# Will this change to a Trainium2 kernel pass its check?

The kernel runs 3 model parts in a row (switch, bloom560, glmedge) on the 8 cores of one Trainium2 chip. It is written with Tile and Bass and kept as a source tree under src/, which a build step joins into one file. The check builds it, runs it in the instruction-level simulator with the race detector on, and compares the outputs with a reference. The source before the change passes.

## The change

~~~diff
--- a/src/bloom/inputs.py
+++ b/src/bloom/inputs.py
@@ -3,8 +3,9 @@
 from src.common.linear import accumulate
 from src.common.stream import Load, matrix
 BL_LOADS = [
-    Load("bl_wo", "bl.qkv", matrix("bloom560_w_o"), 4),
-    Load("bl_up", "experts", matrix("bloom560_w_up"), 2),
+    Load("bl_wo", "experts", matrix("bloom560_w_o"), 4),
+    Load("bl_up", "experts", matrix("bloom560_w_up"), 2, (0, 6)),
+    Load("bl_up", "bl.qkv", matrix("bloom560_w_up"), 2, (6, 8)),
     Load("bl_down", "bl.qkv", matrix("bloom560_w_down"), 4, (0, 8)),
     Load("bl_down", "bl.proj", matrix("bloom560_w_down"), 4, (8, 16)),
 ]
--- a/src/bloom/plan.py
+++ b/src/bloom/plan.py
@@ -7,7 +7,7 @@
     Slot("bl_tail", (3, KQ, 128), "sw.norm", "sw.proj"),
     Slot("bl_ga", (2, KQ), "sw.norm", "sw.proj"),
     Slot("bl_ba", (2, KQ), "sw.norm", "sw.proj"),
-    Slot("bl_wo", (8, D), "bl.qkv", "bl.proj"),
+    Slot("bl_wo", (8, D), "sw.proj", "bl.proj"),
     Slot("bl_up", (KD, FH), "sw.proj", "bl.up"),
     Slot("bl_down", (KF, D), "bl.qkv", "bl.down"),
     Slot("bl_fold", (2, KQ, 128), "sw.proj", "sw.proj", "f32"),
--- a/src/glm/inputs.py
+++ b/src/glm/inputs.py
@@ -4,7 +4,8 @@
 from src.common.stream import Load, matrix
 from src.glm.config import FC, KH
 GL_LOADS = [
-    Load("gl_gate", "bl.qkv", matrix("glmedge_w_gate"), 4),
+    Load("gl_gate", "bl.qkv", matrix("glmedge_w_gate"), 4, (0, 8)),
+    Load("gl_gate", "bl.up", matrix("glmedge_w_gate"), 4, (8, 16)),
     Load("gl_up", "bl.up", matrix("glmedge_w_up"), 4),
     Load("gl_down", "bl.up", matrix("glmedge_w_down"), 2),
 ]
--- a/src/schedule.py
+++ b/src/schedule.py
@@ -62,9 +62,9 @@
     env.vec.turn(LATE, late, "v_late")
     sw_route.busiest(env, t)
     sw_route.setup(env, t)
-    keep_warm(env, 6)
+    keep_warm(env, 12)
     sw_project.project_out(env, t)
-    first = sw_experts.one_round(env, t, meanwhile=lambda: bl_inputs.fold(env, b))
+    first = sw_experts.one_round(env, t, meanwhile=lambda: (keep_warm(env, 10), bl_inputs.fold(env, b)))
     env.enter("sw.combine")
     bl_inputs.load_rows(env, b)
     sw_combine.more_rounds(env, t)
@@ -82,19 +82,20 @@
     env.enter("bl.attn")
     bl_attend.attend(env, b, meanwhile=rest_of_v)
     bl_attend.swap(env, b)
-    keep_warm(env, 12)
+    keep_warm(env, 20)
     env.enter("bl.proj")
     bl_project.project_out(env, b)
     env.enter("bl.up")
-    bl_mlp.up(env, b, meanwhile=lambda i: i % 4 == 3 and gl_inputs.fold(env, i // 4))
+    bl_mlp.up(env, b, meanwhile=lambda i: i % 2 == 0 and 14 <= i < 30 and gl_inputs.fold(env, (i - 14) // 2))
     env.enter("bl.down")
     bl_mlp.down(env, b, meanwhile=lambda: gl_inputs.fold_rest(env))
 def glm(env):
     b, g = env.b, env.g
     gl_output.clear(env, g)
     env.enter("gl.prep")
+    keep_warm(env, 12)
     gl_prep.prepare(env, b, g)
-    keep_warm(env, 16)
+    keep_warm(env, 26)
     env.enter("gl.hidden")
     gl_hidden.hidden(env, g)
     env.enter("gl.down")
~~~

## Review

The diff lengthens the life of bl_wo and splits loads of bl_up and gl_gate by phase. The schedule hunks come first: in what order do the phases, folds and keep_warm calls run?

~~~text
$ cat -n src/schedule.py | sed -n '40,112p'
40	    sw_inputs.load_attention(env, t)
41	    env.find_core()
42	    env.consts.first()
43	    sw_inputs.load_tables(env, t)
44	    sw_inputs.load_own(env, t)
45	    late = env.vec.load(LATE, "v_late_rows")
46	    env.w.open("start")
47	    sw_qkv.norm(env, t)
48	    sw_qkv.gained_weights(env, t)
49	    env.consts.rest()
50	    sw_attend.prepare(env, t)
51	    bl_inputs.clear_folded(env, b)
52	    bl_inputs.load_folded(env, b)
53	    env.enter("sw.qkv")
54	    sw_qkv.project(env, t)
55	    gl_inputs.load_small(env, g)
56	    bl_inputs.alibi(env, b)
57	    env.enter("sw.attn")
58	    t["v"] = env.sb("sw_v")
59	    sw_attend.attend(env, t, meanwhile=lambda: sw_qkv.values(env, t))
60	    sw_attend.swap(env, t)
61	    env.enter("sw.proj")
62	    env.vec.turn(LATE, late, "v_late")
63	    sw_route.busiest(env, t)
64	    sw_route.setup(env, t)
65	    keep_warm(env, 6)
66	    sw_project.project_out(env, t)
67	    first = sw_experts.one_round(env, t, meanwhile=lambda: bl_inputs.fold(env, b))
68	    env.enter("sw.combine")
69	    bl_inputs.load_rows(env, b)
70	    sw_combine.more_rounds(env, t)
71	    sw_combine.output(env, t, first, bl_norm.watch_first(env, t))
72	def bloom(env):
73	    t, b = env.t, env.b
74	    env.enter("bl.norm")
75	    bl_norm.first_norm(env, t, b)
76	    bl_qkv.share(env, b)
77	    keep_warm(env, 22)
78	    env.enter("bl.qkv")
79	    bl_norm.residual(env, t, b)
80	    rest_of_v = bl_qkv.project(env, b)
81	    sw_combine.publish(env, t)
82	    env.enter("bl.attn")
83	    bl_attend.attend(env, b, meanwhile=rest_of_v)
84	    bl_attend.swap(env, b)
85	    keep_warm(env, 12)
86	    env.enter("bl.proj")
87	    bl_project.project_out(env, b)
88	    env.enter("bl.up")
89	    bl_mlp.up(env, b, meanwhile=lambda i: i % 4 == 3 and gl_inputs.fold(env, i // 4))
90	    env.enter("bl.down")
91	    bl_mlp.down(env, b, meanwhile=lambda: gl_inputs.fold_rest(env))
92	def glm(env):
93	    b, g = env.b, env.g
94	    gl_output.clear(env, g)
95	    env.enter("gl.prep")
96	    gl_prep.prepare(env, b, g)
97	    keep_warm(env, 16)
98	    env.enter("gl.hidden")
99	    gl_hidden.hidden(env, g)
100	    env.enter("gl.down")
101	    gl_down.down(env, b, g)
102	    env.enter("gl.out")
103	    gl_output.output(env, g)
~~~

The schedule prints enter calls in order, with one_round at line 67 inside sw.proj and bl_mlp.up at line 89 passing i // 4 to gl_inputs.fold where i % 4 is 3; it opens only "start" by name. Following Load, fold and keep_warm from the diff: where are load groups opened, which lines define fold and keep_warm, and who takes bl_wo, bl_up and gl_gate?

~~~text
$ grep -rnE '\.open\(|def (fold|fold_rest|keep_warm|enter|open|up|matrix|accumulate|one_round)\b|class (Load|Slot)|"(bl_wo|bl_up|gl_gate)"|"experts"' src
src/bloom/inputs.py:6:    Load("bl_wo", "bl.qkv", matrix("bloom560_w_o"), 4),
src/bloom/inputs.py:7:    Load("bl_up", "experts", matrix("bloom560_w_up"), 2),
src/bloom/inputs.py:29:def fold(env, b):
src/bloom/mlp.py:6:def up(env, b, meanwhile):
src/bloom/mlp.py:13:                (env.w["bl_up"][:, k, f * P:(f + 1) * P], b["pair"][who][:, k, :]) for k in range(KD)))
src/bloom/mlp.py:15:                env.w.open("bl.up", first)
src/bloom/project.py:11:            (b["mix_in"][:, c, :], env.w["bl_wo"][:, c, n * 512:(n + 1) * 512]) for c in range(8)))
src/bloom/project.py:13:            env.w.open("bl.proj", first)
src/bloom/plan.py:10:    Slot("bl_wo", (8, D), "bl.qkv", "bl.proj"),
src/bloom/plan.py:11:    Slot("bl_up", (KD, FH), "sw.proj", "bl.up"),
src/bloom/qkv.py:48:                env.w.open("bl.qkv", mm)
src/switch/experts.py:24:                env.w.open("experts", first)
src/switch/experts.py:45:def one_round(env, t, meanwhile=None):
src/switch/inputs.py:9:    Load("sw_down", "experts", matrix("switch_w_down", 0), 3, (6, 12)),
src/schedule.py:46:    env.w.open("start")
src/common/arena.py:10:class Slot:
src/common/arena.py:46:    def enter(self, stage):
src/common/stream.py:7:class Load:
src/common/stream.py:13:def matrix(name, tile=None):
src/common/stream.py:31:    def open(self, window, behind=None):
src/common/env.py:19:    def enter(self, stage):
src/common/linear.py:2:def accumulate(env, out, pairs):
src/common/linear.py:6:def keep_warm(env, turns, bank="mid"):
src/common/attention.py:33:                self.env.w.open(f"{self.layer}.attn", mm)
src/glm/inputs.py:7:    Load("gl_gate", "bl.qkv", matrix("glmedge_w_gate"), 4),
src/glm/inputs.py:14:def fold(env, i):
src/glm/inputs.py:15:    nc, w, gain, k = env.nc, env.w["gl_gate" if i < KH else "gl_up"], env.vec["glmedge_g_m"], i % KH
src/glm/inputs.py:21:def fold_rest(env):
src/glm/plan.py:4:    Slot("gl_gate", (KD, FC), "bl.qkv", "gl.hidden"),
~~~

The grep put Load, matrix and open in src/common/stream.py at lines 7, 13 and 31, the fold of gl_gate at src/glm/inputs.py:14, and windows opened in mlp.py:15, project.py:13, qkv.py:48 and experts.py:24. How does stream.py issue a split Load, on which queues, with what ordering and on which part of the tile?

~~~text
$ cat -n src/common/stream.py | sed -n '1,70p'
1	from dataclasses import dataclass
2	from typing import Callable
3	from src.common.kinds import P
4	from src.common.order import after
5	RING = 6
6	@dataclass
7	class Load:
8	    slot: str
9	    window: str
10	    source: Callable
11	    step: int
12	    part: tuple = (0, None)
13	def matrix(name, tile=None):
14	    def source(env):
15	        w = env.ins[name]
16	        w = w[:, :] if tile is None else w[tile, :, :]
17	        return w.rearrange("(k p) c -> p k c", p=P)
18	    return source
19	class Stream:
20	    def __init__(self, env, loads):
21	        self.env, self.loads, self.tiles, self.turn = env, loads, {}, 0
22	        self.sems = [env.tc.alloc_semaphore(f"stream{i}") for i in range(RING)]
23	    def group(self, tiles, dmas, behind=None):
24	        sem = self.sems[self.turn % RING]
25	        self.turn += 1
26	        with self.env.tc.tile_critical(name="loads", done={(sem, 16 * len(dmas)): tiles}) as section:
27	            for dst, src in dmas:
28	                self.env.nc.sync.dma_start(out=dst, in_=src).then_inc(sem, 16)
29	        if behind is not None:
30	            after(self.env, section, behind)
31	    def open(self, window, behind=None):
32	        for load in self.loads:
33	            if load.window == window:
34	                src = load.source(self.env)
35	                if load.slot not in self.tiles:
36	                    self.tiles[load.slot] = self.env.sb(load.slot)
37	                dst, (first, last) = self.tiles[load.slot], load.part
38	                steps = [slice(k, k + load.step) for k in range(first, last or src.shape[1], load.step)]
39	                self.group([dst], [(dst[:, k, :], src[:, k, :]) for k in steps], behind)
40	    def __getitem__(self, slot):
41	        return self.tiles[slot]
~~~

stream.py issues each Load as one tile_critical group on nc.sync with a ring of RING 6 semaphores, threshold 16 times its dmas, declared for the whole slot tile. From mlp.py:6 and the new lambda i: how far does i run, and where does "bl.up" open relative to meanwhile?

~~~text
$ cat -n src/bloom/mlp.py | sed -n '1,50p'
1	from src.bloom.config import D, KD, KF
2	from src.common.exchange import pair_send
3	from src.common.kinds import ACT, ALU, F32, P
4	from src.common.linear import accumulate, evacuate, halves
5	from src.common.norms import sum_squares
6	def up(env, b, meanwhile):
7	    nc = env.nc
8	    b["hid"] = [env.sb(f"bl_hid{who}") for who in range(2)]
9	    for who in range(2):
10	        for f in range(KF):
11	            ps = env.ps("mid" if f % 2 else "low", [P, P], F32)
12	            first = accumulate(env, ps[:], (
13	                (env.w["bl_up"][:, k, f * P:(f + 1) * P], b["pair"][who][:, k, :]) for k in range(KD)))
14	            if who == 0 and f == KF // 2:
15	                env.w.open("bl.up", first)
16	            nc.scalar.activation(out=b["hid"][who][:, f, :], in_=ps[:], func=ACT.Gelu_apprx_tanh,
17	                                 bias=env.vec["bloom560_b_up"][:, f:f + 1])
18	            meanwhile(who * KF + f)
19	def down(env, b, meanwhile):
20	    nc = env.nc
21	    b["theirs"], b["from"], b["y1"], b["sums"] = (env.sb("bl_" + n) for n in ("theirs", "from", "y1", "sums"))
22	    def share(who, n):
23	        return ((b["hid"][who][:, f, :], env.w["bl_down"][:, f, n * 512:(n + 1) * 512]) for f in range(KF))
24	    def send(ps, n):
25	        evacuate(env, b["theirs"][:, n * 512:(n + 1) * 512], ps[:], "act" if n else "dve")
26	    def keep(ps, n):
27	        part = slice(n * 512, (n + 1) * 512)
28	        nc.vector.tensor_tensor(out=b["y1"][:, part], in0=ps[:], in1=b["x2"][:, part], op=ALU.add)
29	        sum_squares(env, b["sums"][:, n:n + 1], b["y1"][:, part], env.sb("bl_sq")[:])
30	    halves(env, D, lambda ps, n: accumulate(env, ps[:], share(1, n)), send)
31	    pair_send(env, b["from"][:], b["theirs"][:])
32	    meanwhile()
33	    nc.gpsimd.tensor_tensor(out=b["x2"][:], in0=b["x2"][:], in1=b["from"][:], op=ALU.add)
34	    halves(env, D, lambda ps, n: accumulate(env, ps[:], share(0, n)), keep)
~~~

From the ring of six semaphores in stream.py and the Slot class at arena.py:10: which Load and Slot entries exist in src, in which windows and stages, and what are KD, KF, KH, FH, FC, D and KQ, so that turns and bytes can be counted?

~~~text
$ grep -rnE 'Load\(|Slot\(|^[A-Z, ]*\b(KD|KF|KH|FH|FC|D|KQ|P|NF|F)\b[A-Z, ]* = |LOADS|STAGES' src
src/bloom/config.py:1:D = 1024
src/bloom/config.py:2:KD = D // 128
src/bloom/config.py:4:KQ = NEW // 128
src/bloom/config.py:6:F = 4096
src/bloom/config.py:7:FH = F // 2
src/bloom/config.py:8:KF = FH // 128
src/bloom/inputs.py:5:BL_LOADS = [
src/bloom/inputs.py:6:    Load("bl_wo", "bl.qkv", matrix("bloom560_w_o"), 4),
src/bloom/inputs.py:7:    Load("bl_up", "experts", matrix("bloom560_w_up"), 2),
src/bloom/inputs.py:8:    Load("bl_down", "bl.qkv", matrix("bloom560_w_down"), 4, (0, 8)),
src/bloom/inputs.py:9:    Load("bl_down", "bl.proj", matrix("bloom560_w_down"), 4, (8, 16)),
src/bloom/plan.py:4:    Slot("bl_wq", (KQ, 128), "sw.norm", "bl.qkv"),
src/bloom/plan.py:5:    Slot("bl_wk", (KQ, 128), "sw.norm", "bl.qkv"),
src/bloom/plan.py:6:    Slot("bl_wv", (KQ, 128), "sw.norm", "bl.attn"),
src/bloom/plan.py:7:    Slot("bl_tail", (3, KQ, 128), "sw.norm", "sw.proj"),
src/bloom/plan.py:8:    Slot("bl_ga", (2, KQ), "sw.norm", "sw.proj"),
src/bloom/plan.py:9:    Slot("bl_ba", (2, KQ), "sw.norm", "sw.proj"),
src/bloom/plan.py:10:    Slot("bl_wo", (8, D), "bl.qkv", "bl.proj"),
src/bloom/plan.py:11:    Slot("bl_up", (KD, FH), "sw.proj", "bl.up"),
src/bloom/plan.py:12:    Slot("bl_down", (KF, D), "bl.qkv", "bl.down"),
src/bloom/plan.py:13:    Slot("bl_fold", (2, KQ, 128), "sw.proj", "sw.proj", "f32"),
src/bloom/plan.py:14:    Slot("bl_bq", (1,), "sw.proj", "bl.attn", "f32"),
src/bloom/plan.py:15:    Slot("bl_bk", (1,), "sw.proj", "bl.attn", "f32"),
src/bloom/plan.py:16:    Slot("bl_bv", (1,), "sw.proj", "bl.attn", "f32"),
src/bloom/plan.py:17:    Slot("bl_slope_raw", (2,), "sw.qkv", "bl.attn"),
src/bloom/plan.py:18:    Slot("bl_slope", (2,), "sw.qkv", "bl.attn", "f32"),
src/bloom/plan.py:19:    Slot("bl_gap_raw", (SPAN,), "sw.qkv", "sw.attn", "i32"),
src/bloom/plan.py:20:    Slot("bl_bias", (2, SPAN), "sw.qkv", "bl.attn", "f32"),
src/bloom/plan.py:21:    Slot("bl_bo", (D,), "sw.combine", "bl.proj"),
src/bloom/plan.py:22:    Slot("bl_bdown", (D,), "sw.combine", "bl.down"),
src/bloom/plan.py:23:    Slot("bl_x", (D,), "bl.norm", "bl.proj", "f32"),
src/bloom/plan.py:24:    Slot("bl_stats", (4, 6), "sw.combine", "bl.proj", "f32"),
src/bloom/plan.py:25:    Slot("bl_agg", (2,), "sw.combine", "bl.proj", "f32"),
src/bloom/plan.py:26:    Slot("bl_rstd", (1,), "sw.combine", "bl.proj", "f32"),
src/bloom/plan.py:27:    Slot("bl_xh", (D,), "bl.norm", "bl.proj"),
src/bloom/plan.py:28:    Slot("bl_ht", (KQ, 128), "bl.norm", "bl.qkv"),
src/bloom/plan.py:29:    Slot("bl_hall0", (8, 2, 128), "bl.norm", "bl.qkv"),
src/bloom/plan.py:30:    Slot("bl_hall1", (8, 2, 128), "bl.norm", "bl.qkv"),
src/bloom/plan.py:31:    Slot("bl_hall2", (8, 2, 128), "bl.norm", "bl.attn"),
src/bloom/plan.py:32:    *(Slot(f"bl_{name}{n}", (512,), "bl.qkv", "bl.attn") for name in "qk" for n in range(2)),
(159 lines in all)
~~~

mlp.py shows i running to 31 with KF 16 from config.py, and "bl.up" opened at who 0, f 8, so i 8; the list of 159 lines was cut off after src/bloom/plan.py:32, so the ring count is unanswered. Following the fold hunk and glm/inputs.py:14: which rows and engines does fold touch?

~~~text
$ cat -n src/glm/inputs.py | sed -n '1,40p'
1	import concourse.bass as bass
2	from src.common.consts import EXP_LN
3	from src.common.kinds import ALU
4	from src.common.stream import Load, matrix
5	from src.glm.config import FC, KH
6	GL_LOADS = [
7	    Load("gl_gate", "bl.qkv", matrix("glmedge_w_gate"), 4),
8	    Load("gl_up", "bl.up", matrix("glmedge_w_up"), 4),
9	    Load("gl_down", "bl.up", matrix("glmedge_w_down"), 2),
10	]
11	def load_small(env, g):
12	    g["pick"] = env.sb("gl_pick")
13	    env.nc.gpsimd.tensor_copy(out=g["pick"][:], in_=env.consts.odd[:, bass.ds(448 - env.pid * 64, 128)])
14	def fold(env, i):
15	    nc, w, gain, k = env.nc, env.w["gl_gate" if i < KH else "gl_up"], env.vec["glmedge_g_m"], i % KH
16	    tail = env.sb("gl_fold")
17	    nc.scalar.mul(out=tail[:], in_=w[:, k + KH, :], mul=gain[:, k + KH:k + KH + 1])
18	    nc.vector.scalar_tensor_tensor(out=w[:, k, :], in0=w[:, k, :], scalar=gain[:, k:k + 1], in1=tail[:], op0=ALU.mult,
19	                                   op1=ALU.add)
20	    assert FC == 768
21	def fold_rest(env):
22	    for i in range(KH, 2 * KH):
23	        fold(env, i)
24	    env.nc.scalar.preload_act_table_set(EXP_LN)
~~~

fold(i) reads rows k and k+KH of the slot, so each fold of gl_gate needs its second part, opened at i 8 in mlp.py:15 ahead of the first new fold at i 14, if KH is 8 (unread in those lines). From Slot at arena.py:10 and bl_wo now starting in sw.proj: how are slots placed and checked for overlap?

~~~text
$ cat -n src/common/arena.py | sed -n '1,80p'
1	from dataclasses import dataclass
2	from math import prod
3	from concourse import mybir
4	from src.common.kinds import BF16, F32, P
5	SBUF_BYTES = 212_863 // 32 * 32
6	SIZE = {"bf16": 2, "f32": 4, "i32": 4}
7	BANKS = {"wide": (0, 2, 2), "mid": (4, 1, 2), "low": (6, 1, 2)}
8	BANK_BYTES = 2048
9	@dataclass
10	class Slot:
11	    name: str
12	    shape: tuple
13	    first: str
14	    last: str
15	    dtype: str = "bf16"
16	    bufs: int = 1
17	    parts: int = P
18	    @property
19	    def bytes(self):
20	        return -(-prod(self.shape) * SIZE[self.dtype] // 32) * 32
21	def place(slots, order):
22	    at = {stage: i for i, stage in enumerate(order)}
23	    spans = {s.name: (at[s.first], at[s.last]) for s in slots}
24	    assert len(spans) == len(slots), "two slots have one name"
25	    placed, offsets = [], {}
26	    for s in sorted(slots, key=lambda s: (spans[s.name][0] - spans[s.name][1], -s.bytes * s.bufs)):
27	        a, b = spans[s.name]
28	        taken = sorted((o, o + n) for o, n, c, d in placed if c <= b and a <= d)
29	        off = 0
30	        for lo, hi in taken:
31	            if off + s.bytes * s.bufs <= lo:
32	                break
33	            off = max(off, hi)
34	        assert off + s.bytes * s.bufs <= SBUF_BYTES, f"{s.name}: {off} + {s.bytes * s.bufs} bytes do not fit"
35	        placed.append((off, s.bytes * s.bufs, a, b))
36	        offsets[s.name] = off
37	    return offsets
38	class Arena:
39	    def __init__(self, env, slots, order):
40	        self.slots = {s.name: s for s in slots}
41	        self.offsets = place(slots, order)
42	        self.types = {"bf16": BF16, "f32": F32, "i32": mybir.dt.int32}
43	        self.pool = env.stack.enter_context(env.tc.tile_pool(name="arena", bufs=1))
44	        self.banks = env.stack.enter_context(env.tc.psum_pool(name="banks", bufs=1))
45	        self.order, self.now, self.count = list(order), 0, 0
46	    def enter(self, stage):
47	        self.now += 1
48	        assert self.order[self.now - 1] == stage, f"stage {stage} is out of order"
49	    def sbuf(self, name):
50	        s = self.slots[name]
51	        now = self.order[self.now - 1]
52	        live = self.order[self.order.index(s.first):self.order.index(s.last) + 1]
53	        assert now in live, f"{name} lives in {live}, not in {now}"
54	        self.count += 1
55	        return self.pool.tile(
56	            [s.parts, *s.shape], self.types[s.dtype], name=f"{name}_{self.count}", tag=name, bufs=s.bufs,
57	            offset=self.offsets[name])
58	    def psum(self, name, shape, dtype):
59	        first, banks, bufs = BANKS[name]
60	        self.count += 1
61	        assert prod(shape[1:]) * (4 if dtype == F32 else 2) <= banks * BANK_BYTES
62	        return self.banks.tile(
63	            shape, dtype, name=f"{name}_{self.count}", tag=name, bufs=bufs, offset=first * BANK_BYTES,
64	            padded_shape=[P, banks * BANK_BYTES // (4 if dtype == F32 else 2)] if len(shape) == 2 else None)
~~~

arena.py:21-37 shows how slots are placed. From the cut list of slots and loads: which switch loads share the ring of six?

~~~text
$ grep -rnE 'Load\(|Slot\(|^[A-Z]+ = ' src/switch
src/switch/experts.py:5:COLS = EXPERTS * SLOTS
src/switch/experts.py:6:HALF = SLOTS // STACK
src/switch/config.py:1:TOKENS = 1024
src/switch/config.py:2:D = 768
src/switch/config.py:3:KD = D // 128
src/switch/config.py:4:HEADS = 12
src/switch/config.py:5:F = 1536
src/switch/config.py:6:KF = F // 128
src/switch/config.py:7:EXPERTS = 8
src/switch/config.py:8:EPS = 1e-6
src/switch/config.py:9:SLOTS = 32
src/switch/config.py:10:ROUNDS = 4
src/switch/config.py:11:STACK = 2
src/switch/config.py:14:ROW = 2047
src/switch/inputs.py:6:    Load("sw_gate", "start", matrix("switch_w_gate", 0), 2),
src/switch/inputs.py:7:    Load("sw_up", "start", matrix("switch_w_up", 0), 2),
src/switch/inputs.py:8:    Load("sw_down", "start", matrix("switch_w_down", 0), 3, (0, 6)),
src/switch/inputs.py:9:    Load("sw_down", "experts", matrix("switch_w_down", 0), 3, (6, 12)),
src/switch/route.py:3:FAR = 4096.0
src/switch/project.py:5:HALF = D // 2
src/switch/plan.py:5:    Slot("sw_x", (8, D), "sw.norm", "sw.norm"),
src/switch/plan.py:6:    Slot("sw_sq", (D,), "sw.norm", "sw.norm", bufs=2),
src/switch/plan.py:7:    Slot("sw_ss", (2,), "sw.norm", "sw.norm", "f32", bufs=4),
src/switch/plan.py:8:    Slot("sw_xs", (D,), "sw.norm", "sw.norm", bufs=3),
src/switch/plan.py:9:    Slot("sw_ht", (KD, 1024), "sw.norm", "sw.attn"),
src/switch/plan.py:10:    Slot("sw_raw_w", (KD, 192), "sw.norm", "sw.qkv", bufs=3),
src/switch/plan.py:11:    Slot("sw_ga", (KD,), "sw.norm", "sw.norm"),
src/switch/plan.py:12:    Slot("sw_wq", (KD, 128), "sw.norm", "sw.qkv"),
src/switch/plan.py:13:    Slot("sw_wk", (KD, 128), "sw.norm", "sw.qkv"),
src/switch/plan.py:14:    Slot("sw_wv", (KD, 128), "sw.norm", "sw.attn"),
src/switch/plan.py:15:    Slot("sw_bias_a", (BIAS_A,), "sw.norm", "sw.attn"),
src/switch/plan.py:16:    Slot("sw_bias_b", (BIAS_B,), "sw.norm", "sw.attn"),
src/switch/plan.py:17:    Slot("sw_q", (1024,), "sw.qkv", "sw.attn"),
src/switch/plan.py:18:    Slot("sw_qb", (512,), "sw.qkv", "sw.attn"),
src/switch/plan.py:19:    Slot("sw_k", (1024,), "sw.qkv", "sw.attn"),
src/switch/plan.py:20:    Slot("sw_v", (8, 128), "sw.attn", "sw.attn"),
src/switch/plan.py:21:    Slot("sw_mix_t", (8, 128), "sw.norm", "sw.proj"),
src/switch/plan.py:22:    Slot("sw_mix_in", (8, 128), "sw.attn", "sw.proj"),
src/switch/plan.py:23:    Slot("sw_wo", (8, D), "sw.norm", "sw.proj"),
src/switch/plan.py:24:    Slot("sw_own", (D,), "sw.norm", "sw.proj"),
(70 lines in all)
~~~

Arena place() keeps slots with common stages apart and asserts the budget; what Tile does at a reused offset is open. Windows give bl_wo turn 4, bl_up 5 and 6, gl_gate part two 10, gl_up 11, gl_down 12, if no other group caller exists. From experts.py:24 and the one_round hunk: when does "experts" open, and which PSUM tiles are held when meanwhile runs keep_warm?

~~~text
$ cat -n src/switch/experts.py | sed -n '7,70p'
7	def dispatch(env, t):
8	    out = t["out"][:].rearrange("p e (k s) -> p k e s", k=KD)
9	    for k in range(0, KD, 2):
10	        ps = env.ps("low" if k == 2 else "mid", [P, 2, COLS], F32)
11	        for i in range(2):
12	            accumulate(env, ps[:, i, :], [(t["h2"][:, (k + i) * P:(k + i + 1) * P], t["pick"][:])])
13	        evacuate(env, out[:, k:k + 2, :, :], ps[:].rearrange("p k (e s) -> p k e s", e=EXPERTS), "act" if k == 2 else "dve")
14	    all_to_all(env, t["in"][:], t["out"][:], "R p S x -> S p R x")
15	def mlp(env, t, opens):
16	    nc = env.nc
17	    inp = t["in"][:].rearrange("p r (k s) -> p k r s", k=KD)
18	    for f in range(KF):
19	        ps = env.ps("mid" if f % 2 else "low", [P, 2, COLS], F32)
20	        for i, w in enumerate((env.w["sw_gate"], env.w["sw_up"])):
21	            first = accumulate(env, ps[:, i, :].rearrange("p (r s) -> p r s", r=8), (
22	                (w[:, k, f * P:(f + 1) * P], inp[:, k, :, :]) for k in range(KD)))
23	            if f == i == 0 and opens:
24	                env.w.open("experts", first)
25	        act = env.sb("sw_act")
26	        nc.scalar.activation(out=act[:], in_=ps[:, 0, :], func=ACT.Relu)
27	        g, u = (x.rearrange("p (r j c) -> p r j c", r=8, j=STACK) for x in (act[:], ps[:, 1, :]))
28	        hid = t["hid"][:, f, :].rearrange("p (j r c) -> p r j c", j=STACK, r=8)
29	        nc.vector.tensor_tensor(out=hid, in0=g, in1=u, op=ALU.mult)
30	    for j in range(STACK):
31	        for n in range(2):
32	            ps = env.ps("low" if n else "mid", [P, 384], F32)
33	            accumulate(env, ps[:], (
34	                (t["hid"][:, f, j * P:(j + 1) * P], env.w["sw_down"][:, f, n * 384:(n + 1) * 384]) for f in range(KF)))
35	            evacuate(env, t["back"][j][:, n * 384:(n + 1) * 384], ps[:], "act" if n else "dve")
36	    broadcasts(env, [(t["home"][j][:], t["back"][j][:], "rearrange", "R (S c) d -> S (R c) d") for j in range(STACK)])
37	def gather(env, t, out, home, gpick_t, then=lambda n: None):
38	    def product(ps, n):
39	        accumulate(env, ps[:], ((gpick_t[:, j, :], home[j][:, n * 384:(n + 1) * 384]) for j in range(STACK)))
40	    def add(ps, n):
41	        part = slice(n * 384, (n + 1) * 384)
42	        env.nc.vector.tensor_tensor(out=out[:, part], in0=ps[:], in1=t["x2"][:, part], op=ALU.add)
43	        then(n)
44	    halves(env, D, product, add)
45	def one_round(env, t, meanwhile=None):
46	    for n in ("out", "in", "hid"):
47	        t[n] = env.sb("sw_" + n)
48	    t["back"] = [env.sb(f"sw_back{j}") for j in range(STACK)]
49	    t["home"] = [env.sb(f"sw_home{j}" if meanwhile else f"sw_home_more{j}") for j in range(STACK)]
50	    dispatch(env, t)
51	    if meanwhile:
52	        meanwhile()
53	    mlp(env, t, opens=meanwhile is not None)
54	    assert HALF == 16
55	    return t["home"], t["gpick_t"]
~~~

experts.py opens "experts" at line 24, f and i zero, in the first round alone, after meanwhile; dispatch holds no PSUM tile beyond its evacuations in those lines. It also shows all_to_all and broadcasts filling tiles from other cores. The longer bl_wo span can move offsets, so following pair_send and the exchange import in mlp.py: what guards a remote write into a reused address?

~~~text
$ cat -n src/common/exchange.py | sed -n '1,75p'
1	from concourse.bass import Dst, RemoteDMATransfer, Src
2	from src.common.kinds import GROUPS
3	from src.common.routes import CROSSING, FAN_ENGINES, arms, engines_between, peer_of, rank_of, reach
4	def broadcasts(env, transfers):
5	    with env.tc.collective(replica_groups=GROUPS, shared_outs=[t[0] for t in transfers], sems=len(transfers)) as cc:
6	        counts = [cc.remote_dma_broadcast_einops(dst, src, remote_sem=sem, **{kind: pattern})
7	                  for sem, (dst, src, kind, pattern) in zip(cc.sems, transfers)]
8	        for sem, inc, (dst, _, _, _) in zip(cc.sems, counts, transfers):
9	            cc.wait_inc(sem, inc, acquire=[dst])
10	def all_to_all(env, dst, src, pattern):
11	    broadcasts(env, [(dst, src, "rearrange", pattern)])
12	def directed(env, shared, sems=1):
13	    return env.tc.collective(replica_groups=GROUPS, shared_outs=shared, sems=sems, alternate_barrier_sems=True)
14	def pair_send(env, dst, src):
15	    with directed(env, [dst]) as cc:
16	        (recv,) = cc.sems
17	        for arm in arms(env):
18	            peer, mask = peer_of(arm)
19	            cc.remote_dma(dst, src, remote_sem=recv, pid=peer.pnc, routing_id=peer.rid, dma_engine_mask=mask)
20	        cc.wait_inc(recv, 16, acquire=[dst])
21	def fan_out(arm, recv, slot, src, side):
22	    there = [to for to in range(4 * side, 4 * side + 4) if to != rank_of(arm)]
23	    cores = [reach(arm, to)[0] for to in there]
24	    mask = CROSSING if rank_of(arm) // 4 != side else ~CROSSING & 0xFFFF
25	    return RemoteDMATransfer(srcs=[Src(src)], dma_engine_mask=mask,
26	                             dsts=[Dst(slot, rid=core.rid, pnc=core.pnc, write_sem=recv.sem) for core in cores])
27	def from_ranks(env, parts, senders, home):
28	    every, mine, out = home
29	    shared = [dst for dst, _ in parts] + [every[:, :, :]]
30	    with directed(env, shared, len(parts) + 1) as cc:
31	        for arm in arms(env):
32	            rank = rank_of(arm)
33	            if rank in senders:
34	                own = senders.index(rank)
35	                for recv, (dst, src) in zip(cc.sems, parts):
36	                    cc.remote_dma_fused([fan_out(arm, recv, dst[:, own, :], src, side) for side in (0, 1)])
37	                for dst, src in parts:
38	                    env.nc.gpsimd.tensor_copy(out=dst[:, own, :], in_=src)
39	            else:
40	                cc.wait_entry_barrier(synchronizes=[dst for dst, _ in parts])
41	            for recv, (dst, _) in zip(cc.sems, parts):
42	                cc.wait_inc(recv, sum(FAN_ENGINES for r in senders if r != rank), acquire=[dst], block_collective=True)
43	            send_home(cc, arm, cc.sems[-1], every, mine)
44	    def store():
45	        for arm in arms(env):
46	            if not rank_of(arm):
47	                store_home(env, cc, cc.sems[-1], every, mine, out)
48	    return store
49	def slot_of(every, rank):
50	    return every[rank, :, :] if every.shape[0] == 8 else every[:, rank, :]
51	def send_home(cc, arm, recv, every, mine):
52	    if rank_of(arm):
53	        root, mask = reach(arm, 0)
54	        cc.remote_dma(slot_of(every, rank_of(arm)), mine[:], remote_sem=recv, pid=root.pnc, routing_id=root.rid,
55	                      dma_engine_mask=mask)
56	def store_home(env, cc, recv, every, mine, out):
57	    if every.shape[0] == 8:
58	        env.nc.gpsimd.dma_start(out=slot_of(every, 0), in_=mine[:])
59	    else:
60	        env.nc.gpsimd.tensor_copy(out=slot_of(every, 0), in_=mine[:])
61	    cc.wait_inc(recv, sum(engines_between(r, 0) for r in range(1, 8)), acquire=[every[:, :, :]])
62	    if out is not None:
63	        env.nc.gpsimd.dma_start(out=out, in_=every[:, :, :])
64	def to_root(env, every, mine, out, last=False):
65	    with directed(env, [every[:, :, :]]) as cc:
66	        (recv,) = cc.sems
67	        for arm in arms(env):
68	            send_home(cc, arm, recv, every, mine)
69	            if not rank_of(arm):
70	                cc.wait_entry_barrier(synchronizes=[every[:, :, :]])
71	                store_home(env, cc, recv, every, mine, None if last else out)
72	    if last:
73	        env.nc.sync.dma_start(out=out, in_=every[:, :, :])
~~~

exchange.py:14-20 sends to a peer inside a collective and then calls wait_inc on recv with acquire=[dst]. From stream.py:26, tile_critical with done on a ring semaphore: in which library files and lines do tile_critical and done stand?

~~~text
$ grep -rnE 'def tile_critical|\bdone\b.*(sem|:)|sem_clear|semaphore.*(reus|reset|clear|cumulat)' lib/concourse
(library or docs, not printed)
~~~

exchange.py shows remote writes inside collectives naming shared_outs, with explicit entry waits in some paths; these lines do not show that reused addresses are guarded in each. The grep pointed to lib/concourse/tile_rust.pyi, lines 849 and 854, for tile_critical and done. What do they say of relative thresholds, reused semaphores, and two sections writing one tile?

~~~text
$ cat -n lib/concourse/tile_rust.pyi | sed -n '846,925p'
(library or docs, not printed)
~~~

The stub gives only the signature of tile_critical at tile_rust.pyi:849-855; it does not show threshold accounting, a reused semaphore or two sections on one tile, so that stays open. The same holds for SBUF fit and reused offsets, as the printed slot lists were cut off. Do the fold order and the load order hold, so that the changed kernel passes?

## Verdict

1. The change loads bl_wo earlier, splits the bl_up and gl_gate loads, starts the gl folds later and adds keep_warm turns.
2. Weightiest risk: fold (glm/inputs.py:17-19) reads rows k and k+KH, so each fold of gl_gate needs the part now loaded at "bl.up". mlp.py:14-15 opens that at i 8; config.py:6-8 gives KF 16. The old first fold, at i 3, would precede it; the new one is at i 14. That risk is closed.
3. Coverage: old i 3 to 31 and new i 14 to 28 both give folds 0 to 7, and fold_rest starts at KH. The passing old code fits KH 8, which was not read.
4. Blocking: the new gl_gate part stands ahead of gl_up in GL_LOADS, and stream.py:28 issues on nc.sync, behind the matmul of i 8. Other work on that queue (exchange.py:73 is one case) was not read in full; a deadlock is unlikely.
5. Ring of six: stream.py:23-25 puts gate part two on bl_wo's semaphore, gl_up on bl_up rows 0-6's and gl_down on rows 6-8's, if the printed loads are the complete list. The matmuls at project.py:11 and, from i 0 to 7, at mlp.py:13 use those tiles before. Threshold accounting stays open, likely safe.
6. Memory: arena.py:28-34 separates slots that share a stage and asserts fit. The total and the guard of remote writes at moved offsets stay open.
7. keep_warm: experts.py:50-53 places it between dispatch and mlp; its body is open, likely harmless.
Outcome: passes.

Forecast: passes.

## The check

~~~text
tile_stack_switch_bloom560_glmedge.py: 40 modules, 1457 lines
Relative error of output 0 in the simulator: 3.939e-03
Relative error of output 1 in the simulator: 6.661e-03
Relative error of output 2 in the simulator: 7.819e-03
1 passed
~~~

## What the pass rests on

The check passed, so the printed result answers that the changed kernel holds; it does not show why. The weightiest guard is the fold start at i 14 after the load at i 8, which rests on KH, imported from glm/config.py and not yet printed. What is KH, so which rows does the fold at each i read?

~~~text
$ cat -n src/glm/config.py | sed -n '1,20p'
1	D = 2048
2	HALF_D = 1024
3	KD = D // 128
4	KH = KD // 2
5	F = 6144
6	FC = F // 8
7	KF = FC // 128
8	OUT = D // 8
9	EPS = 1e-6
~~~

glm/config.py:1-4 gives KD 16 and KH as half of it. A break of the fold order needs gl_gate and gl_fold live at i below 8: which lines of src name gl_gate, gl_fold, the fold calls and bl_mlp.up, and does any other line write gl_gate?

~~~text
$ grep -rnE 'gl_gate|gl_fold|inputs\.fold|bl_mlp\.up' src
src/schedule.py:67:    first = sw_experts.one_round(env, t, meanwhile=lambda: (keep_warm(env, 10), bl_inputs.fold(env, b)))
src/schedule.py:89:    bl_mlp.up(env, b, meanwhile=lambda i: i % 2 == 0 and 14 <= i < 30 and gl_inputs.fold(env, (i - 14) // 2))
src/schedule.py:91:    bl_mlp.down(env, b, meanwhile=lambda: gl_inputs.fold_rest(env))
src/glm/inputs.py:7:    Load("gl_gate", "bl.qkv", matrix("glmedge_w_gate"), 4, (0, 8)),
src/glm/inputs.py:8:    Load("gl_gate", "bl.up", matrix("glmedge_w_gate"), 4, (8, 16)),
src/glm/inputs.py:16:    nc, w, gain, k = env.nc, env.w["gl_gate" if i < KH else "gl_up"], env.vec["glmedge_g_m"], i % KH
src/glm/inputs.py:17:    tail = env.sb("gl_fold")
src/glm/plan.py:4:    Slot("gl_gate", (KD, FC), "bl.qkv", "gl.hidden"),
src/glm/plan.py:7:    Slot("gl_fold", (FC,), "bl.up", "bl.down", "f32", bufs=3),
~~~

KH is 16 // 2, so 8, and glm/inputs.py:7-8 are the two lines of src that load gl_gate; the slots of gl_gate and gl_fold cover bl.up. Fold 0 thus reads row 8, which comes from the part opened at i 8. If the folds start at i 0 with the same spacing, does the kernel still pass, and which check speaks first?

The start at i 14 keeps every new fold call behind the load of gl_gate rows 8 to 15, which mlp.py:14-15 opens at i 8. With the start at i 0, folds 0 to 3 run at i 0 to 6, ahead of that load in program order. Their scalar.mul at glm/inputs.py:18 reads rows 8 to 11 before anything wrote them through gl_gate. The read should find unwritten bytes or those of an earlier tensor at that address, and the simulator should stop there.

~~~diff
--- a/src/schedule.py
+++ b/src/schedule.py
@@ -86,7 +86,7 @@
     env.enter("bl.proj")
     bl_project.project_out(env, b)
     env.enter("bl.up")
-    bl_mlp.up(env, b, meanwhile=lambda i: i % 2 == 0 and 14 <= i < 30 and gl_inputs.fold(env, (i - 14) // 2))
+    bl_mlp.up(env, b, meanwhile=lambda i: i % 2 == 0 and 0 <= i < 16 and gl_inputs.fold(env, i // 2))
     env.enter("bl.down")
     bl_mlp.down(env, b, meanwhile=lambda: gl_inputs.fold_rest(env))
 def glm(env):
~~~

Bad read: the build should succeed, then the simulator should stop at the scalar.mul of src/glm/inputs.py line 18, likely reporting gl_gate bytes that are uninitialized or potentially conflicting with another tensor.

~~~text
tile_stack_switch_bloom560_glmedge.py: 40 modules, 1457 lines
E   concourse.bass_interp.WorkerFailure: Worker process crashed during simulation: 1 (exit code 1), 2 (exit code 1), 3 (exit code 1), 4 (exit code 1), 5 (exit code 1), 6 (exit code 1), 7 (exit code 1), 8 (exit code 1)
E   Worker 1 raised RuntimeError: Attempt to read data for sbuf tensor gl_gate_417_2372 (id: 268) accessed memory that's potentially conflicting with
E     - sw_gate_18_174 (debug: Some(OpDebugInfo(OpDebugInfoData { op_name: None, tensorizer_id: None, filename: Some("tile_stack_switch_bloom560_glmedge.py"), lineno: Some(86), bass_funcname: Some("common_arena__Arena.sbuf"), kernel_name: Some("test_tile_stack_switch_bloom560_glmedge:timed_kernel"), 
E    [len(self.mem_ids) = 408]
E   caused by RuntimeError: in instruction I-3216: OpDebugInfo(OpDebugInfoData { op_name: None, tensorizer_id: None, filename: Some("tile_stack_switch_bloom560_glmedge.py"), lineno: Some(996), bass_funcname: Some("glm_inputs__fold"), kernel_name: Some("test_tile_stack_switch_bloom560_glmedge:timed_kernel"), 
E   (The other workers' errors are in this exception's `raised`, and on stderr.)
1 failed
~~~

## Why

In src/glm/inputs.py, fold(i) reads gl_gate rows i and i + 8 for i below KH, which is 8. The change moves the load of rows 8 to 15 to "bl.up", which src/bloom/mlp.py opens at i 8, and starts the folds at i 14, so the loads of both rows precede each gate fold in program order. The changed kernel passed. With only the fold start moved to i 0, all eight workers crashed; worker 1's message names fold and a gl_gate read potentially conflicting with sw_gate. The runs do not isolate the ring semaphores, the earlier bl_wo load, the split of bl_up or the added keep_warm turns. In these runs, gate folds issued after the loads of both their rows held, and the version issuing some folds before one of those loads failed.

Read before the verdict: src/schedule.py:40-112, src/common/stream.py:1-70, src/bloom/mlp.py:1-50, src/glm/inputs.py:1-40, src/common/arena.py:1-80, src/switch/experts.py:7-70, src/common/exchange.py:1-75, lib/concourse/tile_rust.pyi:846-925.
